# Will this change to a Trainium2 kernel pass its check?

The kernel runs 3 model parts in a row (olmo, olmoed, whisper) on the 8 cores of one Trainium2 chip. It is written with Tile and Bass and kept as a source tree under src/, which a build step joins into one file. The check builds it, runs it in the instruction-level simulator with the race detector on, and compares the outputs with a reference. The source before the change passes.

## The change

~~~diff
--- a/src/olmo/stages.py
+++ b/src/olmo/stages.py
@@ -53,7 +53,7 @@
         query_or_key(k, k.bank(b, [P, CW], F32, f"k{i}"), "k", i)
     project(k, k.vps[0], "w_v", 0, range(0, 4))
     sent = send_statistics(k, 6)
-    k.stream(k.gu_loads[:5], behind=sent, depth=DEPTH)
+    k.stream(k.gu_loads[:4], behind=sent, depth=DEPTH)
     project(k, k.vps[0], "w_v", 0, range(4, KT))
     k.nc.scalar.copy(k.v[0][:], k.vps[0][:])
 def attention(k):
@@ -102,7 +102,7 @@
     o_project(k, 0, (4, 5))
     keep_warm(k, 3, 6)
     o_project(k, 1, (4, 5))
-    k.stream(k.gu_loads[5:] + k.down_loads, behind=k.ex.gate("y0"), depth=DEPTH)
+    k.stream(k.gu_loads[4:] + k.down_loads, behind=k.ex.gate("y0"), depth=DEPTH)
     x_part(k, 1, (6, 7, 4, 5))
     keep_warm_in(k, 14, k.x2ps[1, 0][:])
 def hidden(k):
--- a/src/olmoed/loads.py
+++ b/src/olmoed/loads.py
@@ -38,7 +38,7 @@
         n = 4 if x < XT - 1 else 2
         for i in range(0, 4, n):
             t = k.tile(f"wd{x}_{i}", [128, n, DT], area=area, at=at + i)
-            loads.append(Load((t, src[:, i : i + n]), piece=2048))
+            loads.append(Load((t, src[:, i : i + n])))
             for j in range(n):
                 k.wd[x, i + j] = t[:, j]
     return loads
--- a/src/olmoed/stages.py
+++ b/src/olmoed/stages.py
@@ -58,5 +58,4 @@
     gate_up_half(k, 1, wait=WAIT_UP)
     hidden(k)
     exchange_hidden(k)
-    keep_warm(k, 46, "warm")
 
--- a/src/schedule.py
+++ b/src/schedule.py
@@ -1,6 +1,7 @@
 from src.common.handover import add_halves, store, store_slots, sums_to_all, sums_to_rank0
 from src.common.isa import P
 from src.common.order import follow
+from src.common.products import keep_warm
 from src.olmo import plan as olmo_plan
 from src.olmo import stages as olmo_stages
 from src.olmo.config import D
@@ -29,12 +30,12 @@
         olmo_stages.output_projection(olmo)
         olmoed_constants(olmoed)
         heads = olmoed_loads.attention_loads(olmoed)
-        olmoed.stream([olmoed_loads.small_load(olmoed), *heads[:4]])
+        olmoed.stream([olmoed_loads.small_load(olmoed), *heads[:5]])
         olmo_stages.hidden(olmo)
         sent = olmo_stages.first_sums(olmo)
-        olmoed.stream(heads[4:5], behind=sent)
+        olmoed.stream(heads[5:6], behind=sent)
         sent = olmo_stages.first_rows(olmo, olmoed.x)
-        olmoed.stream(heads[5:] + olmoed_loads.expert_loads(olmoed), behind=sent)
+        olmoed.stream(heads[6:] + olmoed_loads.expert_loads(olmoed), behind=sent)
         olmoed_plan.receive(olmoed, olmo)
         olmoed_stages.prepare(olmoed)
         olmoed_stages.attention(olmoed)
@@ -52,6 +53,7 @@
     return sums
 def run_olmoed(olmo, olmoed, whisper, sums):
     overflow(olmoed)
+    keep_warm(olmoed, 40, "warm")
     with olmoed.ex.phase(olmoed_plan.SUMS, sums):
         vector_tiles(whisper)
         whisper.stream(whisper_loads.first_loads(whisper))
--- a/src/whisper/cross_kv.py
+++ b/src/whisper/cross_kv.py
@@ -7,8 +7,8 @@
 class CrossKV:
     def __init__(self, k):
         self.k, self.fill, self.n, self.keys_done, self.tiles = k, k.fill, 0, False, 0
-        self.memT = k.tile("memT", [128, KT, KEYS], area="later")
-        self.KTp = k.tile("KTp", [128, 3, KEYS], area="later")
+        self.memT = k.tile("memT", [128, KT, KEYS], area="later", at=44)
+        self.KTp = k.tile("KTp", [128, 3, KEYS], area="later", at=59)
         k.nc.gpsimd.memset(self.KTp[0:64, 2, :], 0.0)
         unit = {"T": self.mem_tiles, "K": self.keys, "H": self.last_head_keys, "V": self.values}
         for what in PLAN["kv_order"].split():
--- a/src/whisper/loads.py
+++ b/src/whisper/loads.py
@@ -16,22 +16,19 @@
     return [(t, out, src[lo:hi, :, :]) for out, lo, hi in cuts]
 def first_loads(k):
     k.maps("mem_raw")
-    return [Load(*gb_parts(k, "a"), *row_parts(k, "b_k", "b_v", "b_q", "b_o"))]
+    small = Load(*gb_parts(k, "a"), *row_parts(k, "b_k", "b_v", "b_q", "b_o"), *vbias_parts(k))
+    piece = PLAN["piece"]
+    return [small, audio(k, (0, 1), piece), audio(k, (2, 3), piece), weight(k, "w_ck", piece), audio(k, (4, 5), piece)]
 def input_loads(k):
     return [
         weight(k, "w_k"),
         weight(k, "w_v"),
         weight(k, "w_q"),
-        Load(*gb_parts(k, "cm"), *row_parts(k, "b_cq", "b_co", "b_down"), *vbias_parts(k)),
-        weight(k, "w_ck"),
-        audio(k, (0,)),
-        audio(k, (1,)),
-        audio(k, (2,)),
+        Load(*gb_parts(k, "cm"), *row_parts(k, "b_cq", "b_co", "b_down")),
         Load(*out_parts(k, "w_o")),
-        audio(k, (3, 4), piece=PLAN["piece"]),
     ]
 def query_loads(k):
-    return [audio(k, (5,), piece=PLAN["piece"]), weight(k, "w_cq", piece=PLAN["piece"])]
+    return [weight(k, "w_cq", piece=PLAN["piece"])]
 def value_loads(k):
     t, src = k.tile("w_up", [128, KT, HID], area="later"), by_partition(k.ins["w_up"])
     up = [(t, t[:, i:i + 2, :], src[:, i:i + 2, :]) for i in range(0, KT, 2)]
--- a/src/whisper/plan.py
+++ b/src/whisper/plan.py
@@ -29,8 +29,8 @@
     sets=("mix", "x1", "maxima", "outputs", "mixA", "mixB", "x2", "down0", "down1", "rows"),
 )
 PLAN = {
-    "warm0": 33, "warm_a": 3, "qkvw": 4, "e3w": 14, "e4w": 17, "e5w": 2, "ln_m": 4,
-    "e1": 10, "e2": 21, "ln_c": 3, "cq": 2, "per_pair": 2,
+    "warm0": 6, "warm_a": 3, "qkvw": 4, "e3w": 14, "e4w": 17, "e5w": 2, "ln_m": 4,
+    "e0": 22, "e1": 4, "e2": 6, "ln_c": 3, "cq": 2, "per_pair": 2,
     "rescale_at": 5,
     "piece": 1280,
     "kv_order": "T00 T01 T10 T11 T20 T21 K00 T30 K01 T31 K02 K03 T40 K04 T41 K05 K06 T50 K07 T51 K08 K09 "
--- a/src/whisper/stages.py
+++ b/src/whisper/stages.py
@@ -27,13 +27,15 @@
 def start(k):
     k.fill = Fill()
     k.gb_a = gain_bias_evac(k, "a", gain_bias_rows(k, "a", "k0"))[0]
+    k.kv = CrossKV(k)
+    k.fill.emit(PLAN["e0"])
+    k.fill.flush()
     keep_warm(k, PLAN["warm0"], "S1")
 def first_norm(k):
     hT = ln_input(k)
     copy_x_own(k)
     return hT
 def self_attention_half(k, hT):
-    k.kv = CrossKV(k)
     keep_warm(k, PLAN["warm_a"], "S1")
     qkv = project_qkv(k, hT)
     keep_warm(k, PLAN["qkvw"], "S1", 256)
~~~

## Review

The diff moves the CrossKV construction in src/whisper/stages.py from self_attention_half to start, and gives memT and KTp fixed places at=44 and at=59 in area later. This look at src/whisper/cross_kv.py, from the first hunk of that file, asks which tiles, banks and engines the early fill units use.

~~~text
$ cat -n src/whisper/cross_kv.py | sed -n '1,80p'
1	from src.common.isa import AF, BF
2	from src.common.order import apart
3	from src.common.products import contract, copies, transposes
4	from src.whisper.config import GH, KEYS, KT
5	from src.whisper.plan import PLAN
6	from src.whisper.vectors import vbias_columns
7	class CrossKV:
8	    def __init__(self, k):
9	        self.k, self.fill, self.n, self.keys_done, self.tiles = k, k.fill, 0, False, 0
10	        self.memT = k.tile("memT", [128, KT, KEYS], area="later")
11	        self.KTp = k.tile("KTp", [128, 3, KEYS], area="later")
12	        k.nc.gpsimd.memset(self.KTp[0:64, 2, :], 0.0)
13	        unit = {"T": self.mem_tiles, "K": self.keys, "H": self.last_head_keys, "V": self.values}
14	        for what in PLAN["kv_order"].split():
15	            self.fill.add(unit[what[0]], int(what[1]), int(what[2:] or 0))
16	    def need_keys(self):
17	        while not self.keys_done:
18	            self.fill.emit(1)
19	        self.fill.flush()
20	    def need_values(self, t):
21	        while self.tiles <= t:
22	            self.fill.emit(1)
23	        if self.tiles == t + 1:
24	            self.fill.flush()
25	    def frames(self, half):
26	        return slice(384 * half, 384 * half + 384)
27	    def mem_tiles(self, t, half):
28	        k = self.k
29	        at = f"k{(2 * t + half) % 3}" if t < 3 else f"S{t % 2}{'ab'[half]}"
30	        ps = k.bank(at, [128, 5, 128], BF, "memT_ps")
31	        transposes(k, ps, [k.mem_raw[t][:, 5 * half + i::KT] for i in range(5)])
32	        self.fill.flush()
33	        [copy] = copies(k, "DA"[half])
34	        self.fill.later(copy, self.memT[:, 5 * half:5 * half + 5, 128 * t:128 * t + 128], ps[:])
35	    def keys(self, half, i):
36	        k, nc, frames = self.k, self.k.nc, self.frames(half)
37	        if i == 0:
38	            self.fill.flush()
39	            self.kp = [k.bank((("k0", "k1"), ("k2", "t0"))[half][p], name="k_ps") for p in range(2)]
40	        for p, ps in enumerate(self.kp):
41	            weight = k.w_ck[:, i, 128 * p:128 * p + 128]
42	            nc.tensor.matmul(ps[:, 0:384], weight, self.memT[:, i, frames], start=(i == 0), stop=(i == KT - 1))
43	        if i == KT - 1:
44	            if half == 0:
45	                vbias_columns(k, "t0")
46	            for p, ps in enumerate(self.kp):
47	                self.fill.later(nc.scalar.activation, self.KTp[:, p, frames], ps[:, 0:384], AF.Identity, bias=k.vb[:, p:p + 1])
48	    def last_head_keys(self, first, _):
49	        k, nc = self.k, self.k.nc
50	        if first == 0:
51	            self.k4 = k.bank("k0", name="k4_ps")
52	        for i in (first, first + 1):
53	            for half in range(2):
54	                out, frames = self.k4[64 * half:64 * half + 64, 0:384], self.memT[:, i, self.frames(half)]
55	                nc.tensor.matmul(out, k.w_ck[:, i, 256:320], frames, start=(i == 0), stop=(i == KT - 1))
56	        if first == KT - 2:
57	            self.keys_done = True
58	            for half in range(2):
59	                rows = slice(64 * half, 64 * half + 64)
60	                dst = self.KTp[64:128, 2, self.frames(half)]
61	                self.fill.later(nc.scalar.activation, dst, self.k4[rows, 0:384], AF.Identity, bias=k.vb[rows, 2:3])
62	    def values(self, t, part):
63	        k = self.k
64	        if part == 0:
65	            self.fill.flush()
66	            self.n += 1
67	            self.vp = k.bank(f"k{self.n % 2}", name="v_ps")
68	        ps, steps = self.vp, range(5 * part, 5 * part + 5)
69	        contract(k, ps[:, 0:320], lambda i: self.memT[:, i, 128 * t:128 * t + 128], lambda i: k.w_cv[:, i, :], steps, part == 0, part == 1)
70	        if part == 1:
71	            self.tiles += 1
72	            [copy] = copies(k, PLAN["v_evac"][t])
73	            self.fill.later(self.store_values, copy, t, ps)
74	    def store_values(self, copy, t, ps):
75	        evac = copy(self.k.Vaug[:, t, :, 0:64], ps[:, 0:320].rearrange("p (h d) -> p h d", h=GH))
76	        apart(self.k, evac, self.k.ones_fill[t], "values and ones are alternating columns, which Tile takes as one span")
~~~

The lines showed T units on banks k0 to k2, then S0 and S1 halves, and K units on k0, k1 or k2, t0, with vbias_columns on t0 at i 9 of half 0. Hazards: a bank taken while a K accumulation is open, emission counts ending mid group, memory shared by memT at 44 and KTp at 59, late weights. This look at the plan hunk asks for the unit order, counts and areas.

~~~text
$ cat -n src/whisper/plan.py | sed -n '1,70p'
1	from src.common.arena import Span
2	from src.common.exchange import Phase
3	from src.common.isa import F32
4	from src.whisper.config import COLS, GH, HALF, PAD, T
5	AREAS = {
6	    "early": Span("mid", 0, 64),
7	    "later": Span("low"),
8	    "act": Span("turn", 12),
9	    "act_m": Span("turn", 0, 8),
10	    "x": Span("turn", 8, 4),
11	    "const": Span("rest", 4, 4),
12	    "act_c": Span("rest", 8, 14),
13	    "recv": Span("rest", 23.75),
14	}
15	EARLY = ("w_k", "w_v", "w_q", "w_ck", "w_cq", "w_o")
16	BANK = {"k0": 0, "k1": 1, "k2": 2, "t0": 3, "S0": 4, "S0a": 4, "S0b": 5, "S1": 6, "S1a": 6, "S1b": 7}
17	PHASE = Phase(
18	    "recv",
19	    {
20	        **{name: ([128, n * (8 * HALF + PAD)],) for name, n in (("recs_f", 3), ("recmA", 1), ("recmB", 2))},
21	        "rec1": ([T, 8, 86], F32),
22	        "mrec": ([T, GH], F32),
23	        "orec": ([128, GH, HALF],),
24	        "rec2": ([T, 8, 86], F32),
25	        "recd0": ([T, 8, COLS // 2],),
26	        "recd1": ([T, 8, COLS // 2],),
27	        "recf": ([T, 8, COLS],),
28	    },
29	    sets=("mix", "x1", "maxima", "outputs", "mixA", "mixB", "x2", "down0", "down1", "rows"),
30	)
31	PLAN = {
32	    "warm0": 33, "warm_a": 3, "qkvw": 4, "e3w": 14, "e4w": 17, "e5w": 2, "ln_m": 4,
33	    "e1": 10, "e2": 21, "ln_c": 3, "cq": 2, "per_pair": 2,
34	    "rescale_at": 5,
35	    "piece": 1280,
36	    "kv_order": "T00 T01 T10 T11 T20 T21 K00 T30 K01 T31 K02 K03 T40 K04 T41 K05 K06 T50 K07 T51 K08 K09 "
37	                "K10 K11 K12 K13 K14 K15 K16 K17 K18 K19 H0 H2 H4 H6 H8 "
38	                "V00 V01 V10 V11 V20 V21 V30 V31 V40 V41 V50 V51",
39	    "v_evac": "AAADDD",
40	}
~~~

The cross_kv lines fix banks per unit, and the diff calls emit and flush in start. This look at src/whisper/stages.py, from its hunk, asks where e1 and e2 are emitted, and where query_loads are streamed.

~~~text
$ cat -n src/whisper/stages.py | sed -n '1,80p'
1	from src.common.order import Fill
2	from src.common.place import Side
3	from src.common.products import keep_warm
4	from src.whisper.config import HALF, T
5	from src.whisper.cross_attn import cross_attention, cross_maxima, cross_output, cross_queries
6	from src.whisper.cross_kv import CrossKV
7	from src.whisper.layernorm import ln_gathered, ln_input
8	from src.whisper.loads import down_loads, query_loads, value_loads
9	from src.whisper.masks import build_perm, copy_x_own, finish_masks
10	from src.whisper.mlp import mlp
11	from src.whisper.plan import PHASE, PLAN
12	from src.whisper.self_attn import project_qkv, self_attention, self_output
13	from src.whisper.vectors import gain_bias_evac, gain_bias_rows
14	def receive_buffers(k):
15	    shared = PHASE.tiles(k)
16	    for t, n in ((k.recs_f, 3), (k.recmA, 1), (k.recmB, 2)):
17	        k.nc.gpsimd.memset(t[:, 8 * n * HALF:], 0.0)
18	    k.recs = k.recs_f[:, 0:24 * HALF].rearrange("p (r c) -> p r c", r=8)
19	    k.recd = (k.recd0[:], k.recd1[:])
20	    k.nc.gpsimd.memset(k.recf[:, 1:], 0.0)
21	    return shared
22	def prepare(k):
23	    k.maps("gates")
24	    k.side = Side(k, "const")
25	    build_perm(k)
26	    finish_masks(k)
27	def start(k):
28	    k.fill = Fill()
29	    k.gb_a = gain_bias_evac(k, "a", gain_bias_rows(k, "a", "k0"))[0]
30	    keep_warm(k, PLAN["warm0"], "S1")
31	def first_norm(k):
32	    hT = ln_input(k)
33	    copy_x_own(k)
34	    return hT
35	def self_attention_half(k, hT):
36	    k.kv = CrossKV(k)
37	    keep_warm(k, PLAN["warm_a"], "S1")
38	    qkv = project_qkv(k, hT)
39	    keep_warm(k, PLAN["qkvw"], "S1", 256)
40	    self_attention(k, *qkv)
41	    k.stream(query_loads(k), behind=k.gates["mix"])
42	    k.fill.emit(PLAN["e1"])
43	    self_output(k)
44	    k.fill.emit(PLAN["e2"])
45	def cross_attention_half(k):
46	    hT = ln_gathered(k, k.rec1, k.gb_c, k.perm[:], "c")
47	    k.stream(value_loads(k), behind=k.gates["ln_c"])
48	    cross_queries(k, hT)
49	    diag = cross_maxima(k)
50	    k.stream(down_loads(k), behind=k.gates["maxima"])
51	    cross_attention(k, diag)
52	    cross_output(k)
53	def last_norm(k):
54	    k.hT_m = ln_gathered(k, k.rec2, k.gb_m, k.c.ident[0:T, 0:T], "m")
55	def last_product(k):
56	    mlp(k, k.hT_m)
~~~

The diff changes keep_warm and the streams in src/schedule.py. This look at that file asks in which phases the Whisper start, the loads and the OLMoE stages run.

~~~text
$ cat -n src/schedule.py | sed -n '1,80p'
1	from src.common.handover import add_halves, store, store_slots, sums_to_all, sums_to_rank0
2	from src.common.isa import P
3	from src.common.order import follow
4	from src.olmo import plan as olmo_plan
5	from src.olmo import stages as olmo_stages
6	from src.olmo.config import D
7	from src.olmoed import loads as olmoed_loads
8	from src.olmoed import plan as olmoed_plan
9	from src.olmoed import stages as olmoed_stages
10	from src.olmoed.constants import constants as olmoed_constants
11	from src.olmoed.down import down
12	from src.olmoed.overflow import overflow
13	from src.whisper import loads as whisper_loads
14	from src.whisper import plan as whisper_plan
15	from src.whisper import stages as whisper_stages
16	from src.whisper.config import T as TEXT
17	from src.whisper.masks import fills_on_pool, masks_on_pool
18	from src.whisper.vectors import vector_tiles
19	def run(olmo, olmoed, whisper):
20	    olmoed.tile("x", [P, D], area="x")
21	    sums = run_olmo(olmo, olmoed, whisper)
22	    run_olmoed(olmo, olmoed, whisper, sums)
23	    run_whisper(olmo, olmoed, whisper)
24	def run_olmo(olmo, olmoed, whisper):
25	    with olmo.ex.phase(olmo_plan.PHASE, [*olmo_plan.PHASE.tiles(olmo), olmoed.x]):
26	        olmo_stages.start(olmo)
27	        olmo_stages.queries_keys_values(olmo)
28	        olmo_stages.attention(olmo)
29	        olmo_stages.output_projection(olmo)
30	        olmoed_constants(olmoed)
31	        heads = olmoed_loads.attention_loads(olmoed)
32	        olmoed.stream([olmoed_loads.small_load(olmoed), *heads[:4]])
33	        olmo_stages.hidden(olmo)
34	        sent = olmo_stages.first_sums(olmo)
35	        olmoed.stream(heads[4:5], behind=sent)
36	        sent = olmo_stages.first_rows(olmo, olmoed.x)
37	        olmoed.stream(heads[5:] + olmoed_loads.expert_loads(olmoed), behind=sent)
38	        olmoed_plan.receive(olmoed, olmo)
39	        olmoed_stages.prepare(olmoed)
40	        olmoed_stages.attention(olmoed)
41	        olmoed_stages.partial_rows(olmoed)
42	        olmoed_stages.routing(olmoed)
43	        olmoed.stream(olmoed_loads.late_expert_loads(olmoed))
44	        olmoed_stages.finished_rows(olmoed)
45	        olmo_stages.last_rows(olmo)
46	        olmoed.stream(olmoed_loads.down_loads(olmoed, range(5)))
47	        masks_on_pool(whisper)
48	        sums = olmoed_plan.SUMS.tiles(olmoed)
49	        olmoed.nc.gpsimd.memset(olmoed.halves[TEXT:, 1:], 0.0)
50	        olmoed_stages.experts(olmoed)
51	        whisper_stages.prepare(whisper)
52	    return sums
53	def run_olmoed(olmo, olmoed, whisper, sums):
54	    overflow(olmoed)
55	    with olmoed.ex.phase(olmoed_plan.SUMS, sums):
56	        vector_tiles(whisper)
57	        whisper.stream(whisper_loads.first_loads(whisper))
58	        down(olmoed)
59	        sums_to_all(olmoed, olmoed.y, olmoed.halves, TEXT)
60	        fills_on_pool(whisper)
61	        sent = olmoed.ex.let_go(olmoed.y[0:1, 0:1])
62	        whisper.stream(whisper_loads.input_loads(whisper), behind=sent)
63	        whisper_stages.start(whisper)
64	        whisper.tile("x", [P, D], area="x")
65	        add_halves(olmoed, olmoed.halves, whisper.x, range(3), slice(0, TEXT))
66	        sums_to_rank0(olmoed, olmoed.y, olmoed.halves, TEXT)
67	def run_whisper(olmo, olmoed, whisper):
68	    with whisper.ex.phase(whisper_plan.PHASE, whisper_stages.receive_buffers(whisper)):
69	        hT = whisper_stages.first_norm(whisper)
70	        add_halves(olmoed, olmoed.halves, whisper.x, (3,), slice(0, TEXT))
71	        add_halves(olmoed, olmoed.halves, whisper.x, range(4), slice(TEXT, P))
72	        whisper_stages.self_attention_half(whisper, hT)
73	        whisper_stages.cross_attention_half(whisper)
74	        whisper_stages.last_norm(whisper)
75	        stores = [
76	            store(olmo, olmo.out[0:P, :], olmoed.x[:], whisper.nc.sync),
77	            store_slots(olmo, olmo.out[P:, :], olmo.out_all, whisper.nc.sync),
78	            store(olmoed, olmoed.out[:, :], whisper.x[:], whisper.nc.sync),
79	        ]
80	        follow(whisper.tc, stores[0].ins, whisper.gates["ln_m"], "stores behind an exchange")
~~~

The diff places memT and KTp with at=44 and at=59 in area later. This search over src/, from the at and area arguments in that hunk, asks which tiles use an area.

~~~text
$ grep -rnE 'area=|def area|area\b.*at\b|\.tile\(' src
src/olmoed/stages.py:18:    k.tile("st", [T, 2], F32, "early")
src/olmoed/down.py:10:    dns = [k.tile(f"dn{n}", [128, DT], area="late") for n in range(2)]
src/olmoed/down.py:34:    k.tile("y", [T, DT], area="late")
src/olmoed/down.py:39:    rows = k.tile("last_rows", [128, 4, 128], area="tail", at=0)
src/olmoed/down.py:46:    out = k.tile("last_by_token", [128, 4, T], area="tail", at=1)
src/olmoed/experts.py:10:    k.hT = [k.tile(f"hT{n}", [128, 4, XC * CAP], area="late") for n in range(4)]
src/olmoed/experts.py:23:    k.tile("rstd2", [T, 1], F32, "slots")
src/olmoed/experts.py:24:    sum_squares(k, k.rstd2[:], k.x2, k.tile("sq_junk2", [T, D], area="tail", at=0)[:])
src/olmoed/experts.py:27:    nc.scalar.copy(out=k.tile("x2_cols", [T, DT], area="cols")[:], in_=k.x2[:, of_member(k, DT, TEAM)])
src/olmoed/experts.py:46:    act, hid = k.tile("act", [128, F], F32, "late"), k.tile("hid", [128, F], area="late")
src/olmoed/experts.py:54:    k.tile("hidT", [128, 4, 128], area="late")
src/olmoed/routing.py:6:    mask = k.tile("mask", [T, n], area="early")
src/olmoed/routing.py:10:    slot = k.tile("slot", [T, n], F32, "slots")
src/olmoed/routing.py:13:    take = k.tile("take_all", [T, n, CAP], area="early")
src/olmoed/routing.py:16:    nc.vector.tensor_copy(out=k.tile("take", [T, XC * CAP], area="slots")[:], in_=own)
src/olmoed/routing.py:17:    nc.vector.tensor_copy(out=k.tile("take_f", [T, XC * CAP], F32, "slots")[:], in_=own)
src/olmoed/routing.py:20:    put, blocks = k.tile("put", [128, TEAM, T], area="slots"), [flat[:, r * 128 : (r + 1) * 128] for r in range(TEAM)]
src/olmoed/routing.py:24:    mask = k.tile("count_mask", [16, 8 * X], area="early")
src/olmoed/routing.py:30:    count = k.tile("count", [1, X], F32, "early")
src/olmoed/routing.py:32:    nc.vector.tensor_reduce(out=k.tile("top_count", [1, 1], I32, "slots")[:], in_=count[:], axis=AX.X, op=ALU.max)
src/olmoed/routing.py:35:    cols = k.tile("slot_cols", [T, XC + 1], F32, "slots")
src/olmoed/routing.py:40:    nc.vector.tensor_copy(out=k.tile("r_slot", [128, 1], F32, "slots")[:], in_=ps[:, XC : XC + 1])
src/olmoed/routing.py:41:    k.tile("gr_slot", [128, 1], F32, "slots")
src/olmoed/overflow.py:12:    k.tile("over", [T, DT], area="slots")
src/olmoed/overflow.py:20:    stage = [k.tile(f"over_w{i}", [128, 8, F], area="over_a") for i in range(2)]
src/olmoed/overflow.py:21:    team = k.tile("over_team", [128, TEAM, 4, T], area="over_a")
src/olmoed/overflow.py:39:    hT = k.tile("over_hT", [128, KT, T], area="over_b")
src/olmoed/overflow.py:45:    rstd = k.tile("over_rstd", [T, 1], F32, "over_b")
src/olmoed/overflow.py:46:    sum_squares(k, rstd[:], k.x2, k.tile("over_junk", [T, D], area="over_b")[:])
src/olmoed/overflow.py:48:    gate = k.tile("over_gate", [T, XC], F32, "over_b")
src/olmoed/overflow.py:62:    act, hid = k.tile("over_act", [T, F], F32, "over_b"), k.tile("over_hid", [T, F], area="over_b")
src/olmoed/overflow.py:67:    hidT = k.tile("over_hidT", [128, 4, T], area="over_b")
src/olmoed/constants.py:8:    diagonal(g, k.tile("half_ident", [128, 128], area="const")[:], 0.5)
src/olmoed/constants.py:9:    triangle(g, k.tile("before", [128, 128], area="const")[:], 1.0, 0.0, lower=False, strict=True)
src/olmoed/constants.py:11:        k.tile("iota", [128, CAP], F32, "const")[:], pattern=[[1, CAP]], base=0, channel_multiplier=0,
src/olmoed/constants.py:14:    selector(g, k.tile("statsel", [2 * CORES, 2], F32, "const")[:], 2, fill=1.0 / D)
src/olmoed/constants.py:15:    g.tensor_copy(k.tile("all_k", [2 * CORES, T], F32, "const")[:], k.statsel[:, 1:2].to_broadcast([2 * CORES, T]))
src/olmoed/constants.py:16:    g.memset(k.tile("rowsel", [128, TR, STEP], area="const")[:], 0.0)
src/olmoed/constants.py:18:    g.memset(k.tile("own", [128, TR, STEP], area="const")[:], 0.0)
src/olmoed/constants.py:24:    k.nc.vector.tensor_copy(out=k.tile("ga", [128, KT], F32, "const")[:], in_=ps[:].rearrange("p h f -> p (h f)"))
(186 lines in all)
~~~

The order is 22 units up to K09, so e0 22 ends exactly on closing K0; schedule.py starts Whisper inside the SUMS phase after down. Areas later and early are Span low and mid 0, 64. This look at src/common/arena.py, imported by plan.py line 1, asks how at becomes an address and whether low may overlap an earlier kernel's tiles.

~~~text
$ cat -n src/common/arena.py | sed -n '1,80p'
1	from itertools import combinations, cycle
2	from typing import NamedTuple
3	from concourse import mybir
4	from src.common.isa import BF, F32, PSUM
5	KIB = 1024
6	ZONES = {"low": (0, 64), "mid": (64, 32), "high": (96, 32), "turn": (128, 32), "const": (160, 8), "rest": (168, 39.75)}
7	BANK_BYTES = 2048
8	class Span(NamedTuple):
9	    zone: str
10	    lo: float = 0
11	    size: float | None = None
12	    over: tuple = ()
13	    def range(self):
14	        start, whole = ZONES[self.zone]
15	        first = int((start + self.lo) * KIB)
16	        return first, first + int((whole - self.lo if self.size is None else self.size) * KIB)
17	def check_areas(layer, spans):
18	    for m, n in combinations(spans, 2):
19	        (a, b), (c, d) = spans[m].range(), spans[n].range()
20	        assert b <= c or d <= a or m in spans[n].over or n in spans[m].over, f"{layer}: areas {m} and {n} share bytes"
21	class Area:
22	    def __init__(self, pool, name, span):
23	        self.pool, self.name, self.places = pool, name, {}
24	        self.lo, self.hi = span.range()
25	        self.next = self.lo
26	    def tile(self, name, shape, dtype=BF, at=None):
27	        size = mybir.dt.size(dtype)
28	        for n in shape[1:]:
29	            size *= n
30	        size = -(-size // 32) * 32
31	        if at is not None:
32	            offset = self.lo + int(at * KIB)
33	        else:
34	            offset, room = self.places.setdefault(name, (self.next, size))
35	            assert size <= room, f"{name}: the first tile of this name was smaller"
36	            self.next = max(self.next, offset + room)
37	        assert self.lo <= offset and offset + size <= self.hi, f"{name}: area {self.name} is {offset + size - self.hi} bytes too small"
38	        return self.pool.tile(shape, dtype, name=name, tag=f"{name}_{offset}", offset=offset)
39	class Arena:
40	    def __init__(self, tc, stack):
41	        self.sbuf = stack.enter_context(tc.tile_pool(name="arena", bufs=1))
42	        self.psum = stack.enter_context(tc.tile_pool(name="banks", bufs=1, space=PSUM))
43	    def areas(self, layer, spans):
44	        check_areas(layer, spans)
45	        return {name: Area(self.sbuf, f"{layer}.{name}", span) for name, span in spans.items()}
46	    def bank(self, i, shape, dtype=F32, name="ps"):
47	        return self.psum.tile(shape, dtype, name=f"{name}_b{i}", tag=f"{name}_b{i}", offset=BANK_BYTES * i)
48	class Banks:
49	    def __init__(self, arena, names, turn):
50	        self.arena, self.names, self.turn = arena, names, cycle(turn)
51	    def tile(self, at, shape, dtype=F32, name="ps"):
52	        return self.arena.bank(self.names.get(at, at), shape, dtype, name)
53	    def next(self, shape, dtype=F32):
54	        return self.arena.bank(next(self.turn), shape, dtype)
~~~

Open is whether the second K half opened by e1 survives self_output, which stages.py runs between e1 and e2: e1 is 4 units and e2 is 6, so K10 to K19 are split by self_output. This look at src/whisper/self_attn.py asks which banks and fill emissions lie between.

~~~text
$ cat -n src/whisper/self_attn.py | sed -n '1,80p'
1	from src.common.exchange import GATHER
2	from src.common.isa import ALU, F32, bcast_lead, bcast_mid
3	from src.common.products import contract
4	from src.common.softmax import exponents, inverse_ln, row_max
5	from src.whisper.config import COLS, GH, HALF, KT, PAIR_AT, T
6	from src.whisper.layernorm import residual_payload, split_residual
7	from src.whisper.vectors import gain_bias_evac, gain_bias_rows, open_with_bias
8	def project_qkv(k, hTs):
9	    nc, (flat, hT) = k.nc, hTs
10	    k_ps, v_ps = k.bank("S0a", name="k_s_ps"), k.bank("S0b", name="v_s_ps")
11	    pk = k_ps[:, 0:3 * T].rearrange("p (a t) -> p a t", a=3)
12	    q_ps = k.bank("t0", name="q_s_ps")
13	    pq = q_ps[:, 0:3 * HALF].rearrange("p (a t) -> p a t", a=3)
14	    def proj(ps, n, w, t):
15	        for p, at in enumerate(PAIR_AT):
16	            nc.tensor.matmul(ps[:, p, :], k.row[n][:, at:at + 128], k.c.ones[0:1, 0:t], start=True, stop=False)
17	            contract(k, ps[:, p, :], lambda i: w[:, i, at:at + 128], lambda i: hT[:, i, 0:t], range(KT), first=False)
18	    kT = k.tile("kT", [128, 3, T], area="act")
19	    v = k.tile("v", [T, GH + 1, 64], area="act")
20	    nc.gpsimd.memset(v[:, GH, :], 0.0)
21	    proj(pk, "b_k", k.w_k, T)
22	    nc.scalar.copy(kT[:], pk[:])
23	    open_with_bias(k, v_ps[:, 0:320], "b_v")
24	    contract(k, v_ps[:, 0:320], lambda i: flat[:, T * i:T * i + 128], lambda i: k.w_v[:, i, :], range(KT), first=False)
25	    nc.scalar.copy(v[:, 0:GH, :], v_ps[0:T, 0:320].rearrange("t (h d) -> t h d", h=GH))
26	    proj(pq, "b_q", k.w_q, HALF)
27	    nc.vector.tensor_scalar(k.QBs[64:128, :, 1, :], pq[64:128, :, :], 0.125, None, ALU.mult)
28	    nc.scalar.mul(k.QBs[0:64, 0:2, 0, :], pq[0:64, 0:2, :], 0.125)
29	    return kT, v
30	def diagonals(k, ident, x, name):
31	    n = x.shape[0]
32	    d = k.tile(name, [n, GH, n], area="act")
33	    k.nc.vector.tensor_tensor(d[:], bcast_lead(ident, GH), bcast_mid(x[:], n), ALU.mult)
34	    return d
35	def head_at(h):
36	    return (h // 2, h % 2) if h < 4 else (2, 1)
37	def self_attention(k, kT, v):
38	    nc, QB, ident, ones = k.nc, k.QBs, k.c.ident, k.c.ones
39	    s_ps, t_ps = k.bank("S1a", name="sa_ps"), k.bank("S1b", name="st_s_ps")
40	    s5 = s_ps[0:HALF, 0:GH * T].rearrange("q (h k) -> q h k", h=GH)
41	    nc.tensor.matmul(s5[:], ident[0:HALF, 0:HALF], bcast_lead(k.maskq[:], GH), start=True, stop=False)
42	    for h in range(GH):
43	        p, s = head_at(h)
44	        nc.tensor.matmul(s5[:, h, :], QB[:, p, s, :], kT[:, p, :], start=False, stop=(h == GH - 1))
45	    gb = gain_bias_rows(k, "cm", "k1")
46	    nm = k.tile("nm_s", [HALF, GH], F32, "const")
47	    row_max(k, nm[:], s5[:])
48	    diag = diagonals(k, ident[0:HALF, 0:HALF], nm, "diag_s")
49	    k.gb_c, k.gb_m = gain_bias_evac(k, "cm", gb)
50	    tq = GH * HALF
51	    t5 = t_ps[0:T, 0:tq]
52	    nc.tensor.matmul(t5.rearrange("k (h q) -> k h q", h=GH), ident[0:T, 0:T], bcast_lead(k.maskk[:], GH), start=True, stop=False)
53	    for p in range(3):
54	        q = QB[:, p, p // 2:, :].rearrange("d s t -> d (s t)")
55	        nc.tensor.matmul(t5[:, 2 * HALF * p:min(2 * HALF * (p + 1), tq)], kT[:, p, :], q, start=False, stop=False)
56	    nc.tensor.matmul(t5, ones[0:HALF, 0:T], diag[:].rearrange("q h t -> q (h t)"), start=False, stop=True)
57	    pT = k.tile("pT_s", [T, GH, HALF], area="act")
58	    exponents(k, pT[:], t5.rearrange("k (h q) -> k h q", h=GH))
59	    O, L = k.bank("S0a", [128, 3, HALF], name="o_s_ps"), k.bank("S0b", [128, 3, HALF], name="l_s_ps")
60	    def per_head(dst, src):
61	        for h in range(GH):
62	            lo, n = 64 * (h % 2), (1 if h < 4 else 2)
63	            nc.tensor.matmul(dst[lo:lo + 64 * n, h // 2, :], src(h, n), pT[:, h, :], start=True, stop=True)
64	    rl = k.tile("rl_s", [128, 3, HALF], F32, "act")
65	    per_head(L, lambda h, n: ones[0:T, 0:64 * n])
66	    inverse = inverse_ln(k, rl[:], L[:])
67	    next(inverse)
68	    per_head(O, lambda h, n: v[:, h:h + n, :].rearrange("t h d -> t (h d)"))
69	    next(inverse)
70	    k.gates["mix"] = nc.vector.tensor_tensor(k.mix[:].rearrange("p t b -> p b t"), O[:], rl[:], ALU.mult)
71	    k.ex.swap(k.recs, k.mix[:].rearrange("p t b -> p (t b)"), "mix", repeat=GATHER)
72	def self_output(k):
73	    nc = k.nc
74	    yps = k.bank("t0", name="y1_ps")
75	    y, at = yps[:, 0:COLS], [(g, b) for g in range(4) for b in range(3)]
76	    open_with_bias(k, y, "b_o")
77	    nc.tensor.matmul(y, k.c.ident[0:T, :], k.x_own[:], start=False, stop=False)
78	    mixT = lambda i: k.recs_f[:, 288 * at[i][0] + at[i][1]:288 * at[i][0] + at[i][1] + 3 * 127 + 1:3]
79	    contract(k, y, mixT, lambda i: k.w_o[:, *at[i], :], range(len(at)), first=False)
80	    pay = residual_payload(k, yps[0:T, 0:COLS], "1")
~~~

The diff reorders the audio, w_ck and vbias loads in src/whisper/loads.py. This look at that file asks in which areas mem_raw, w_ck, w_up and the other weights are made.

~~~text
$ cat -n src/whisper/loads.py | sed -n '1,60p'
1	from src.common.stream import Load, by_partition, weight_load
2	from src.whisper.config import COLS, D, HID, KT
3	from src.whisper.plan import EARLY, PLAN
4	from src.whisper.vectors import gb_parts, row_parts, vbias_parts
5	def weight(k, name, piece=None):
6	    return weight_load(k, name, "early" if name in EARLY else "later", piece)
7	def audio(k, tiles, piece=None):
8	    for t in tiles:
9	        k.mem_raw[t] = k.tile(f"mem_raw{t}", [128, D], area="early")
10	    return Load(*((k.mem_raw[t], k.ins["mem"][128 * t:128 * t + 128, :]) for t in tiles), piece=piece)
11	def out_parts(k, name):
12	    src = k.ins[name][:, :].rearrange("(g c) n -> c g n", g=4)
13	    t = k.tile(name, [128, 4, 3, COLS], area="early" if name in EARLY else "later")
14	    k.nc.gpsimd.memset(t[64:128, :, 2, :], 0.0)
15	    cuts = ((t[:, :, 0, :], 0, 128), (t[:, :, 1, :], 128, 256), (t[0:64, :, 2, :], 256, 320))
16	    return [(t, out, src[lo:hi, :, :]) for out, lo, hi in cuts]
17	def first_loads(k):
18	    k.maps("mem_raw")
19	    return [Load(*gb_parts(k, "a"), *row_parts(k, "b_k", "b_v", "b_q", "b_o"))]
20	def input_loads(k):
21	    return [
22	        weight(k, "w_k"),
23	        weight(k, "w_v"),
24	        weight(k, "w_q"),
25	        Load(*gb_parts(k, "cm"), *row_parts(k, "b_cq", "b_co", "b_down"), *vbias_parts(k)),
26	        weight(k, "w_ck"),
27	        audio(k, (0,)),
28	        audio(k, (1,)),
29	        audio(k, (2,)),
30	        Load(*out_parts(k, "w_o")),
31	        audio(k, (3, 4), piece=PLAN["piece"]),
32	    ]
33	def query_loads(k):
34	    return [audio(k, (5,), piece=PLAN["piece"]), weight(k, "w_cq", piece=PLAN["piece"])]
35	def value_loads(k):
36	    t, src = k.tile("w_up", [128, KT, HID], area="later"), by_partition(k.ins["w_up"])
37	    up = [(t, t[:, i:i + 2, :], src[:, i:i + 2, :]) for i in range(0, KT, 2)]
38	    return [weight(k, "w_cv"), Load(*up, *out_parts(k, "w_co"))]
39	def down_loads(k):
40	    k.w_down = [k.tile(f"w_down{j}", [128, D], area="later") for j in range(5)]
41	    return [Load(*((t, k.ins["w_down"][128 * j:128 * j + 128, :]) for j, t in enumerate(k.w_down)))]
~~~

self_attn.py shows self_output taking bank t0 as y1_ps at line 74, after e1; with e1 4, K10 to K13 leave a sum open on k2 and t0 (cross_kv lines 39 to 42), and arena.py line 47 gives one fixed offset. This search in lib/concourse asks how Tile treats an overlapping tile still used later: release, wait or error.

~~~text
$ grep -rnE 'overlap|released|deadlock|Deadlock|offset is not None' lib/concourse/tile.py
(library or docs, not printed)
~~~

The search pointed to lib/concourse/tile.py near lines 93 and 2724 and did not settle what happens to an older overlapping tile used later. This search of docs asks what the Tile pages say about tiles at the same offset, their release, and a later use of a released tile.

~~~text
$ grep -rnE 'overlapping (tile|slot|offset)|same offset|released tile|release.{0,60}(tile|slot)|(tile|slot).{0,60}release|after (it is|it was|its) release|stale' docs
(library or docs, not printed)
~~~

The search pointed to docs/trainium-docs/programming-models/02-tile.md lines 246 and 281: a release per tile depending on the tile's accessors, and, within a pool, a write to bytes of an older tile waiting for the users of that tile. This look there asks whether an overlap whose older tile is used afterwards ends in a cycle of waits.

~~~text
$ cat -n docs/trainium-docs/programming-models/02-tile.md | sed -n '240,300p'
(library or docs, not printed)
~~~

Also open is the byte side: first_loads now carries audio and w_ck into area early, mid 0 to 64, before down in schedule.py, and memT lies in low 44 to 59. This look at src/olmoed/plan.py, the plan of the kernel that runs before, asks which of its areas share those bytes.

~~~text
$ cat -n src/olmoed/plan.py | sed -n '1,60p'
1	from src.common.arena import Span
2	from src.common.exchange import Phase
3	from src.common.isa import CORES
4	from src.olmo.plan import flat
5	from src.olmoed.config import DT, F, T, TEAM
6	AREAS = {
7	    "low": Span("low"),
8	    "mid": Span("mid"),
9	    "attn": Span("high"),
10	    "high": Span("high", over=("attn",)),
11	    "const": Span("const", 5.75, 2.25),
12	    "early": Span("mid", 0, 16, over=("mid",)),
13	    "xT": Span("turn", 0, 4),
14	    "junk": Span("turn", 12, 4),
15	    "rows": Span("turn", 20, 4),
16	    "hidden": Span("turn", 0, 8, over=("xT",)),
17	    "over_a": Span("mid", 0, 20, over=("mid", "early")),
18	    "over_c": Span("mid", 20, 8, over=("mid",)),
19	    "tail": Span("turn", 8, 4),
20	    "turn": Span("turn", 12, over=("junk", "rows")),
21	    "x": Span("rest", 0, 4),
22	    "slots": Span("rest", 22.5, 3.5),
23	    "out": Span("rest", 26, 4),
24	    "over_b": Span("rest", 26, 12.75, over=("out",)),
25	    "late": Span("rest", 26, 12.75, over=("out", "over_b")),
26	    "cols": Span("rest", 38.75, 1),
27	}
28	GATE_UP_AT = {
29	    ("w_gate", 0): [("low", 8 * e) for e in range(4)],
30	    ("w_up", 0): [("low", 32 + 8 * e) for e in range(4)],
31	    ("w_gate", 1): (("mid", 16), ("mid", 24), ("high", 0), ("high", 8)),
32	    ("w_up", 1): (("high", 16), ("high", 24), ("mid", 0), ("mid", 8)),
33	}
34	DOWN_AT = [("turn", 4 * x) for x in range(5)] + [("low", 4 * x) for x in range(11)]
35	TURN = (0, 1, 2, 3, 4)
36	BANK = {"warm": 5, "sums0": 6, "sums1": 7}
37	def receive(k, before):
38	    k.st_every = before.ssq_all[0 : 2 * CORES]
39	    k.parts, k.x2, k.x2_tile = flat(before.y_all1), flat(before.y_all0), before.y_all0
40	    k.hid_all = k.parts.rearrange("p (r f) -> p r f", r=TEAM)
41	OVERFLOW = Phase("over_c", {"over_every": ([128, CORES, F],)}, sets=("over",))
42	SUMS = Phase("hidden", {"halves": ([T, CORES, DT],)}, sets=("y", "y_rest"))
~~~

The docs page showed that Tile gives each tile a release depending on the tile's accessors and that, within a pool, a write to bytes of an older tile waits for that tile's users; src/olmoed/plan.py line 34 keeps down weights in low 0 to 44, clear of memT at 44. What remains is whether the build succeeds with y1_ps on the open bank t0.

## Verdict

1. The change moves CrossKV and 22 fill units into start and sets e1 to 4, e2 to 6. The order in plan.py lines 36 to 38 makes unit 22 K09, so e0 closes the half-0 sums.
2. e1 then emits K10 to K13. cross_kv.py lines 37 to 42 open k2 and t0 (k_ps); K14 to K19 come with e2, after self_output.
3. self_attn.py line 74 takes t0 for y1_ps between them. plan.py line 16 makes t0 bank 3; arena.py line 47 gives both tiles offset 2048*3.
4. Before, e1=10 ended at T31 with k0 and k1 open; K1 began in e2, after y1_ps was taken, so t0 was free at self_output.
5. Now y1_ps waits for the release of k_ps, which depends on its accessors K14 to K19. These matmuls use the older tile after y1_ps. Under `tc.manual_schedule()` in src/main.py PE issues them in the written order, behind y1_ps, so the waits likely close a cycle, which the build finds. This weighs most: deadlock.
6. Bytes: DOWN_AT uses low 0 to 44, memT starts at 44 and, with KTp at 59, fits low. That is closed against the down weights.
7. Open: the later area's automatic tiles against memT at 44, the early loads against the down stage and overflow in mid, and the moved keep_warm on bank 5. These were not followed to their end and weigh less.

Forecast: deadlock.

## The check

~~~text
tile_stack_olmo_olmoed_whisper.py: 49 modules, 2283 lines
E   concourse.bass_interp.DeadlockException: Deadlock detected!
E   Tile y1_ps_b3_3696 (needed by I-3697, InstMatmult from src/common/products.py:25) is waiting for a slot of tag 'y1_ps_b3' (without tag= or offset=, a tile's tag is its name) of pool 'banks' (bufs=1); live tiles on the bytes of that tag's free slots: k_ps_b3_3687.
E   If tiles on the same bytes must be live at the same time, give one of them other bytes, for example with offset= or a larger ring window.
Core 0 deadlocked waiting for tile slot y1_ps_b3_3696 (space=PSUM, bytes=262144, tag=Some("y1_ps_b3_banks_98")) in I-3697
(cores stuck: [0]; every core's waits and its program are in check.log)
1 failed
~~~

## Finding the cause

The run answered: the build stopped because y1_ps on bank 3 needs the bytes of the live tile k_ps_b3. A cure needs a bank free during self_output. From the bank call in src/whisper/self_attn.py line 74, this search asks which banks the Whisper code takes and where fills are emitted.

~~~text
$ grep -rnE 'bank\(|keep_warm|fill\.|gain_bias_rows\(|vbias_columns\(|yps|BANK' src/whisper
src/whisper/cross_attn.py:3:from src.common.products import contract, keep_warm
src/whisper/cross_attn.py:12:    qps = k.bank("S0a", name="q_ps")
src/whisper/cross_attn.py:20:    k.fill.emit(PLAN["cq"])
src/whisper/cross_attn.py:30:        S = {s: k.bank(f"S{s}", [128, 2, 512], name="sc_ps") for s in heads}
src/whisper/cross_attn.py:38:        k.fill.emit(PLAN["per_pair"])
src/whisper/cross_attn.py:52:    ps = k.bank("t0", name="a_ps")
src/whisper/cross_attn.py:60:    ol = k.bank("k2", name="ol_ps")
src/whisper/cross_attn.py:63:        st = k.bank(("S0a", "S0b", "S1a", "S1b")[t % 4], name="st_ps")
src/whisper/cross_attn.py:76:        k.fill.emit(1)
src/whisper/cross_attn.py:87:    k.fill.drain()
src/whisper/cross_attn.py:108:    keep_warm(k, PLAN["e3w"], "S1")
src/whisper/cross_attn.py:109:    yps = k.bank("t0", name="y2_ps")
src/whisper/cross_attn.py:110:    y, at = yps[:, 0:COLS], [(g, b) for g in range(4) for b in range(3)]
src/whisper/cross_attn.py:119:    pay = residual_payload(k, yps[0:T, 0:COLS], "2")
src/whisper/cross_attn.py:121:    nc.vector.tensor_tensor(k.tile("x2", [T, COLS], F32, "act_m")[:], yps[0:T, 0:COLS], k.x1r[:], ALU.add)
src/whisper/cross_attn.py:122:    keep_warm(k, PLAN["e4w"], "k0")
src/whisper/stages.py:3:from src.common.products import keep_warm
src/whisper/stages.py:29:    k.gb_a = gain_bias_evac(k, "a", gain_bias_rows(k, "a", "k0"))[0]
src/whisper/stages.py:31:    k.fill.emit(PLAN["e0"])
src/whisper/stages.py:32:    k.fill.flush()
src/whisper/stages.py:33:    keep_warm(k, PLAN["warm0"], "S1")
src/whisper/stages.py:39:    keep_warm(k, PLAN["warm_a"], "S1")
src/whisper/stages.py:41:    keep_warm(k, PLAN["qkvw"], "S1", 256)
src/whisper/stages.py:44:    k.fill.emit(PLAN["e1"])
src/whisper/stages.py:46:    k.fill.emit(PLAN["e2"])
src/whisper/cross_kv.py:15:            self.fill.add(unit[what[0]], int(what[1]), int(what[2:] or 0))
src/whisper/cross_kv.py:18:            self.fill.emit(1)
src/whisper/cross_kv.py:19:        self.fill.flush()
src/whisper/cross_kv.py:22:            self.fill.emit(1)
src/whisper/cross_kv.py:24:            self.fill.flush()
src/whisper/cross_kv.py:30:        ps = k.bank(at, [128, 5, 128], BF, "memT_ps")
src/whisper/cross_kv.py:32:        self.fill.flush()
src/whisper/cross_kv.py:34:        self.fill.later(copy, self.memT[:, 5 * half:5 * half + 5, 128 * t:128 * t + 128], ps[:])
src/whisper/cross_kv.py:38:            self.fill.flush()
src/whisper/cross_kv.py:39:            self.kp = [k.bank((("k0", "k1"), ("k2", "t0"))[half][p], name="k_ps") for p in range(2)]
src/whisper/cross_kv.py:45:                vbias_columns(k, "t0")
src/whisper/cross_kv.py:47:                self.fill.later(nc.scalar.activation, self.KTp[:, p, frames], ps[:, 0:384], AF.Identity, bias=k.vb[:, p:p + 1])
src/whisper/cross_kv.py:51:            self.k4 = k.bank("k0", name="k4_ps")
src/whisper/cross_kv.py:61:                self.fill.later(nc.scalar.activation, dst, self.k4[rows, 0:384], AF.Identity, bias=k.vb[rows, 2:3])
src/whisper/cross_kv.py:65:            self.fill.flush()
(65 lines in all)
~~~

The earlier read stopped at line 80 of src/whisper/self_attn.py, at residual_payload. This look at the rest of that file asks what reads yps after the sum and whether any fill unit follows while it is live.

~~~text
$ cat -n src/whisper/self_attn.py | sed -n '72,100p'
72	def self_output(k):
73	    nc = k.nc
74	    yps = k.bank("t0", name="y1_ps")
75	    y, at = yps[:, 0:COLS], [(g, b) for g in range(4) for b in range(3)]
76	    open_with_bias(k, y, "b_o")
77	    nc.tensor.matmul(y, k.c.ident[0:T, :], k.x_own[:], start=False, stop=False)
78	    mixT = lambda i: k.recs_f[:, 288 * at[i][0] + at[i][1]:288 * at[i][0] + at[i][1] + 3 * 127 + 1:3]
79	    contract(k, y, mixT, lambda i: k.w_o[:, *at[i], :], range(len(at)), first=False)
80	    pay = residual_payload(k, yps[0:T, 0:COLS], "1")
81	    k.ex.swap(k.rec1[:], pay[:], "x1", repeat=GATHER)
82	    x1 = k.tile("x1", [T, COLS], F32, "act_m")
83	    nc.scalar.copy(x1[:], yps[0:T, 0:COLS])
84	    k.x1b, k.x1r = split_residual(k, x1, "1")
~~~

residual_payload, split_residual and ln_gathered are imported or called from src/whisper/layernorm.py. This look asks which banks they take, where they emit fills and until when they read y1_ps.

~~~text
$ cat -n src/whisper/layernorm.py | sed -n '1,80p'
1	from src.common.isa import AF, ALU, BF, F32
2	from src.common.norms import inv_rms
3	from src.common.products import keep_warm, transposes
4	from src.whisper.config import COLS, D, EPS, KT, PAD, T
5	from src.whisper.plan import PLAN
6	EVAC = (("D", (0, 1, 2)), ("A", (3, 4)), ("D", (5, 6, 7)), ("A", (8, 9)))
7	READY = (0, 3, 1, 4, 2, 5, 8, 6, 9, 7)
8	def rstd_of(k, mv, tag):
9	    rstd = k.tile("rstd_" + tag, [T, 1], F32, "const")
10	    inv_rms(k, rstd[:], mv[:, 1:2], EPS)
11	    return rstd
12	def transpose_h(k, h, gb, perm, tag):
13	    nc, (gain, bias) = k.nc, gb
14	    flat = k.tile("hT_" + tag, [128, KT * T + PAD], area="act_m" if tag == "m" else "act")
15	    nc.gpsimd.memset(flat[:, KT * T:], 0.0)
16	    hT = flat[:, 0:KT * T].rearrange("p (k t) -> p k t", k=KT)
17	    views = []
18	    for (_, ks), at in zip(EVAC, ("S0a", "S1a", "S0b", "S1b")):
19	        ps = k.bank(at, [128, len(ks), T], BF, f"tr_{tag}{at}")
20	        views.append(ps)
21	        transposes(k, ps, [h[:, i::KT] for i in ks], perm)
22	    if tag == "c":
23	        k.fill.emit(PLAN["ln_c"])
24	    if tag == "m":
25	        keep_warm(k, PLAN["ln_m"], "t0")
26	    for (eng, ks), ps in zip(EVAC, views):
27	        for n, i in enumerate(ks):
28	            if eng == "D":
29	                nc.vector.tensor_scalar(hT[:, i, :], ps[:, n, :], gain[:, i:i + 1], bias[:, i:i + 1], ALU.mult, ALU.add)
30	            else:
31	                nc.scalar.activation(hT[:, i, :], ps[:, n, :], AF.Identity, bias=bias[:, i:i + 1], scale=gain[:, i:i + 1])
32	    return flat, hT
33	def ln_input(k):
34	    v, x = k.nc.vector, k.x[0:T, 0:D]
35	    st, mv = k.tile("st_a", [T, 4, 6], F32, "const"), k.tile("mv_a", [T, 2], F32, "const")
36	    for i in range(4):
37	        v.bn_stats(st[:, i, :], x[:, 320 * i:320 * (i + 1)])
38	    v.bn_aggr(mv[:], st[:])
39	    rstd = rstd_of(k, mv, "a")
40	    h = k.tile("h_a", [T, D], area="act")
41	    v.tensor_scalar(h[:], x, mv[:, 0:1], rstd[:], ALU.subtract, ALU.mult)
42	    return transpose_h(k, h, k.gb_a, k.perm[:], "a")
43	def residual_payload(k, ps, tag):
44	    pay = k.tile("pay_" + tag, [T, 86], F32, "act_m")
45	    pb = pay[:].bitcast(BF)[:, 0:COLS]
46	    k.nc.vector.tensor_copy(pb, ps)
47	    k.nc.vector.bn_stats(pay[:, 80:86], pb)
48	    return pay
49	def split_residual(k, x, tag):
50	    xb, rest = k.tile("xb_" + tag, [T, COLS], area="act_m"), k.tile("xr_" + tag, [T, COLS], F32, "act_m")
51	    k.nc.gpsimd.tensor_copy(xb[:], x[:])
52	    k.nc.gpsimd.tensor_tensor(rest[:], x[:], xb[:], ALU.subtract)
53	    return xb, rest
54	def ln_gathered(k, rec, gb, perm, tag):
55	    v = k.nc.vector
56	    mv = k.tile("mv_" + tag, [T, 2], F32, "const")
57	    k.gates["ln_" + tag] = v.bn_aggr(mv[:], rec[:, :, 80:86])
58	    rstd = rstd_of(k, mv, tag)
59	    x = rec[:].bitcast(BF)[:, :, 0:COLS]
60	    h = k.tile("h_" + tag, [T, D], area="act_m" if tag == "m" else "act")
61	    v.tensor_scalar(h[:].rearrange("t (r c) -> t r c", r=8), x, mv[:, 0:1], rstd[:], ALU.subtract, ALU.mult)
62	    return transpose_h(k, h, gb, perm, tag)
~~~

The reads showed y1_ps read in src/whisper/self_attn.py until the copy at line 83, no fill unit in lines 72 to 84, and k4_ps taking k0 from unit H0. With e0 22 the K0 sums on k0 are flushed in start. This patch asks whether k0 serves y1_ps while k2 and t0 stay open.

The message names y1_ps_b3, which waits for bytes that the live tile k_ps_b3 holds. The change to src/whisper/plan.py sets e0 to 22, e1 to 4 and e2 to 6. The first 22 units end at K09, so e1 emits K10 to K13, which take k2 and t0 in src/whisper/cross_kv.py line 39 and leave the sum open. Then self_output takes t0 for y1_ps in src/whisper/self_attn.py line 74, and e2 emits K14 to K19 into the older tile afterwards. The release of k_ps depends on those later matmuls, and the build stopped with y1_ps still waiting for the slot. Before, e1 at 10 ended at T31 with the open sums on k0 and k1. Now k0 is free at that point: its sum is flushed in start and the next fill unit on it, H0, comes after self_output and e2.

~~~diff
--- a/src/whisper/self_attn.py
+++ b/src/whisper/self_attn.py
@@ -71,7 +71,7 @@
     k.ex.swap(k.recs, k.mix[:].rearrange("p t b -> p (t b)"), "mix", repeat=GATHER)
 def self_output(k):
     nc = k.nc
-    yps = k.bank("t0", name="y1_ps")
+    yps = k.bank("k0", name="y1_ps")
     y, at = yps[:, 0:COLS], [(g, b) for g in range(4) for b in range(3)]
     open_with_bias(k, y, "b_o")
     nc.tensor.matmul(y, k.c.ident[0:T, :], k.x_own[:], start=False, stop=False)
~~~

The build likely finds a slot for y1_ps in bank 0, the scheduler should no longer report a deadlock, and the 8-core run likely passes. The byte hazards of area later and of the early loads are not fully read, so a second failure there remains possible.

~~~text
tile_stack_olmo_olmoed_whisper.py: 49 modules, 2283 lines
Relative error of output 0 in the simulator: 4.606e-03
Relative error of output 1 in the simulator: 5.827e-03
Relative error of output 2 in the simulator: 6.940e-03
1 passed
~~~

## Why

In src/whisper/plan.py the change sets e0 to 22, e1 to 4 and e2 to 6. The first 22 units end at K09, so e1 emits K10 to K13, which open the k_ps sums on k2 and t0 (src/whisper/cross_kv.py, line 39). self_output in src/whisper/self_attn.py then took t0 for y1_ps, while K14 to K19 of the same sums came only with e2, after self_output. The build stopped with y1_ps_b3 waiting for bytes of the live tile k_ps_b3. With y1_ps moved to k0 and nothing else altered, the check passed, which bears out the bank clash.

In these runs the build failed when self_output took a bank on which a key sum was still open, and held when the open sums lay on other banks than y1_ps.

Read before the verdict: src/whisper/cross_kv.py:1-80, src/whisper/plan.py:1-70, src/whisper/stages.py:1-80, src/schedule.py:1-80, src/common/arena.py:1-80, src/whisper/self_attn.py:1-80, src/whisper/loads.py:1-60, docs/trainium-docs/programming-models/02-tile.md:240-300, src/olmoed/plan.py:1-60.
